# Will this change to a Trainium2 kernel pass its check?

The kernel runs 3 model parts in a row (vitl, musicgen, llama1b) on the 8 cores of one Trainium2 chip. It is written with Tile and Bass and kept as a source tree under src/, which a build step joins into one file. The check builds it, runs it in the instruction-level simulator with the race detector on, and compares the outputs with a reference. The source before the change passes.

## The change

~~~diff
--- a/src/common/consts.py
+++ b/src/common/consts.py
@@ -4,6 +4,7 @@
     def __init__(self, k):
         place = lambda name, shape, dtype=BF16: k.arena.place("const", name, shape, dtype)
         self.ident = place("ident", [128, 128])
+        self.eye24 = self.ident[0:OWN, 0:OWN]
         self.mask = place("mask", [TILE, TILE])
         self.sel = place("sel", [TILE, 2, OWN])
         self.sel12 = place("sel12", [TILE, 12])
--- a/src/common/owner.py
+++ b/src/common/owner.py
@@ -3,12 +3,17 @@
 from src.common.warm import OWN as OWN_WARM
 from src.common.warm import warm
 LR = (LEFT, RIGHT)
-def sum_rows(k, s, w, residual):
-    nc = k.nc
-    banks = [k.banks.of(w.h, 0, i)[0:OWN, :] for i in (0, 1)]
-    for bank, cols in zip(banks, LR):
-        for i, (lhsT, rows) in enumerate(residual):
-            nc.tensor.matmul(bank, lhsT=lhsT, rhs=rows[:, cols], start=i == 0, stop=False)
+def row_banks(k, w):
+    return [k.banks.of(w.h, 0, i)[0:OWN, :] for i in (0, 1)]
+def open_sums(k, name, w, residual):
+    with k.section(name) as s:
+        for bank, cols in zip(row_banks(k, w), LR):
+            for i, (lhsT, rows) in enumerate(residual):
+                ins = k.nc.tensor.matmul(bank, lhsT=lhsT, rhs=rows[:, cols], start=i == 0, stop=False)
+        s.pe(ins)
+        s.until(s.pe, k.banks.of(w.h, 0, 0), k.banks.of(w.h, 0, 1), *k.tensors_of(*(x for pair in residual for x in pair)))
+def sum_rows(k, s, w):
+    nc, banks = k.nc, row_banks(k, w)
     if OWN_WARM[w.h]:
         warm(k, s, k.banks.of(w.h, 1, 0), OWN_WARM[w.h])
         s.until(s.pe, k.banks.of(w.h, 1, 0))
@@ -25,37 +30,47 @@
         a = s.act(nc.scalar.activation(out=top[:, LR[i]], in_=banks[i], func=F.Copy))
     s.ends(s.act, top)
     return a
+def low_part(k, s, w, out, banks):
+    for bank, cols in zip(banks, LR):
+        s.dve(k.nc.vector.tensor_tensor(out=w.low[:, cols], in0=bank, in1=out[:, cols], op=A.subtract))
+    s.until(s.dve, w.low, out)
+    return s.dve.n
 def own_norm(k, s, w, out, banks, eps, low):
     nc, m = k.nc, w.moments
+    act, dve, pool = s.act, s.dve, s.pool
     nc.vector.wait_ge(s.pe.sem, s.pe.n)
-    stat = s.dve(nc.vector.bn_stats(out=m.raw[0:OWN, 0, :], in_=banks[0]))
-    pe, act, dve = s.pe, s.act, s.dve
-    top = top_part(k, s, out, banks, lambda i: (pe.sem, pe.n) if i else (dve.sem, stat))
+    stat = dve(nc.vector.bn_stats(out=m.raw[0:OWN, 0, :], in_=banks[0]))
+    pe = s.pe.sem, s.pe.n
+    top = top_part(k, s, out, banks, lambda i: pe if i else (dve.sem, stat))
     nc.vector.wait_ge(act.sem, top - 1)
-    s.dve(nc.vector.bn_stats(out=m.raw[0:OWN, 1, :], in_=banks[1]))
+    dve(nc.vector.bn_stats(out=m.raw[0:OWN, 1, :], in_=banks[1]))
     r, b = scales(k, s, m, OWN, eps)
+    norm = dict(func=F.Identity, bias=m.rs[0:OWN, 1:2], scale=m.rs[0:OWN, 0:1])
     if w.h:
-        nc.scalar.wait_ge(s.pool.sem, b)
-        s.act(nc.scalar.activation(out=w.yn[:, LEFT], in_=banks[0], func=F.Identity, bias=m.rs[0:OWN, 1:2], scale=m.rs[0:OWN, 0:1]))
-    else:
-        nc.vector.wait_ge(s.pool.sem, r)
-        nc.vector.wait_ge(act.sem, top)
-        s.dve(nc.vector.tensor_scalar(out=w.yn[:, LEFT], in0=banks[0], scalar1=m.mv[0:OWN, 0:1], scalar2=m.rs[0:OWN, 0:1], op0=A.subtract, op1=A.mult))
-        s.ends(s.dve, w.yn)
-        nc.scalar.wait_ge(s.pool.sem, b)
-    a = s.act(nc.scalar.activation(out=w.yn[:, RIGHT], in_=banks[1], func=F.Identity, bias=m.rs[0:OWN, 1:2], scale=m.rs[0:OWN, 0:1]))
-    s.ends(s.act, w.yn)
+        if low:
+            nc.vector.wait_ge(act.sem, top)
+            nc.scalar.wait_ge(dve.sem, low_part(k, s, w, out, banks))
+        nc.scalar.wait_ge(pool.sem, b)
+        for bank, cols in zip(banks, LR):
+            act(nc.scalar.activation(out=w.yn[:, cols], in_=bank, **norm))
+        s.ends(act, w.yn)
+        return
+    nc.vector.wait_ge(pool.sem, r)
+    nc.vector.wait_ge(act.sem, top)
+    dve(nc.vector.tensor_scalar(out=w.yn[:, LEFT], in0=banks[0], scalar1=m.mv[0:OWN, 0:1], scalar2=m.rs[0:OWN, 0:1], op0=A.subtract, op1=A.mult))
+    s.ends(dve, w.yn)
+    nc.scalar.wait_ge(pool.sem, b)
+    a = act(nc.scalar.activation(out=w.yn[:, RIGHT], in_=banks[1], **norm))
+    s.ends(act, w.yn)
     if low:
         nc.vector.wait_ge(act.sem, a)
-        s.dve(nc.vector.tensor_tensor(out=w.low[:, LEFT], in0=banks[0], in1=out[:, LEFT], op=A.subtract))
-        s.dve(nc.vector.tensor_tensor(out=w.low[:, RIGHT], in0=banks[1], in1=out[:, RIGHT], op=A.subtract))
-def own(k, name, w, residual, eps=None, low=False, out=None):
-    out = w.top if out is None else out
+        low_part(k, s, w, out, banks)
+def own(k, name, w, out, eps=None, low=False):
     with k.section(name) as s:
-        banks = sum_rows(k, s, w, residual)
+        banks = sum_rows(k, s, w)
         if eps is None:
-            pe, n = s.pe, s.pe.n
-            top_part(k, s, out, banks, lambda i: (pe.sem, n))
+            pe = s.pe.sem, s.pe.n
+            top_part(k, s, out, banks, lambda i: pe)
         else:
             own_norm(k, s, w, out, banks, eps, low)
             s.until(s.dve, *w.moments.all())
@@ -64,6 +79,4 @@
         for count in (s.act, s.dve):
             s.until(count, k.banks.of(w.h, 0, 0), k.banks.of(w.h, 0, 1))
         s.until(s.pe, *w.recv, k.consts.sel)
-        s.until(s.dve, *([w.low, out] if low else []))
-        s.until(s.pe, *k.tensors_of(*(x for pair in residual for x in pair), but=[out, w.low] if low else [out]))
 
--- a/src/common/warm.py
+++ b/src/common/warm.py
@@ -1,4 +1,4 @@
-OWN, MIX, FLIP = (0, 6), (0, 0), (8, 0)
+OWN, MIX, FLIP = (0, 0), (0, 0), (4, 0)
 def warm(k, s, bank, n):
     zero = k.consts.zero
     if n:
--- a/src/llama1b/gate.py
+++ b/src/llama1b/gate.py
@@ -3,14 +3,17 @@
 from src.llama1b.config import ROWS
 def gate(k, p):
     nc = k.nc
-    r = p.scale[:, 2:3]
     with k.section("llama_gate") as s:
         for i in range(16):
             for w, b in ((p.gate, 2), (p.up, 0)):
                 for h, cols in enumerate((LEFT, RIGHT)):
                     ins = nc.tensor.matmul(k.banks[b + h][0:ROWS, :], lhsT=p.hT[:, i, :], rhs=w[i // 4][:, i % 4, cols], start=i == 0, stop=i == 15)
-        n = s.pe(ins)
-        nc.scalar.wait_ge(s.pe.sem, n)
+        s.pe(ins)
+        s.until(s.pe, p.hT, *p.gate, *p.up, *k.banks.t[0:4])
+def hidden(k, p):
+    nc = k.nc
+    r = p.scale[:, 2:3]
+    with k.section("llama_hidden") as s:
         for h, cols in enumerate((LEFT, RIGHT)):
             a = s.act(nc.scalar.activation(out=p.act[:, cols], in_=k.banks[2 + h][0:ROWS, :], func=F.Silu, bias=0.0, scale=r))
             nc.vector.wait_ge(s.act.sem, a)
@@ -23,7 +26,7 @@
             n = s.pe(ins)
             nc.vector.wait_ge(s.pe.sem, n)
             s.dve(nc.vector.tensor_copy(out=p.hidT[:, 4 * h : 4 * h + 4, :].rearrange("p m t -> p (m t)"), in_=b[:, 0 : 4 * ROWS]))
-        s.until(s.pe, p.hT, p.hid, *p.gate, *p.up, k.consts.ident)
+        s.until(s.pe, p.hid, k.consts.ident)
         s.until(s.act, p.scale)
         s.until(s.dve, p.act, p.hidT, p.scale, *k.banks.t[0:4])
 
--- a/src/musicgen/own.py
+++ b/src/musicgen/own.py
@@ -1,12 +1,14 @@
-from src.common.owner import own
+from src.common.owner import open_sums, own
 from src.musicgen.config import EPS
-def after_attention(k, p, h, before):
-    w = k.half[h]
-    own(k, f"mg_own{h}", w, [(k.consts.ident[0:24, 0:24], before)], EPS, low=True)
+def open_input(k, p, h, rows):
+    open_sums(k, f"mg_open{h}", k.half[h], [(k.consts.eye24, rows)])
+def open_rows(k, name, h):
+    w, eye = k.half[h], k.consts.eye24
+    open_sums(k, f"mg_open_{name}{h}", w, [(eye, w.top), (eye, w.low)])
+def after_attention(k, p, h):
+    own(k, f"mg_own{h}", k.half[h], k.half[h].top, EPS, low=True)
 def after_cross(k, p, h):
-    w, eye = k.half[h], k.consts.ident[0:24, 0:24]
-    own(k, f"mg_own_cross{h}", w, [(eye, w.top), (eye, w.low)], EPS, low=True)
+    own(k, f"mg_own_cross{h}", k.half[h], k.half[h].top, EPS, low=True)
 def result(k, p, h):
-    w, eye = k.half[h], k.consts.ident[0:24, 0:24]
-    own(k, f"mg_out{h}", w, [(eye, w.top), (eye, w.low)])
+    own(k, f"mg_out{h}", k.half[h], k.half[h].top)
 
--- a/src/musicgen/prepare.py
+++ b/src/musicgen/prepare.py
@@ -2,7 +2,7 @@
 from src.common import fold
 from src.common.ops import F, group
 def source(k, p):
-    nc, bank = k.nc, k.banks[3]
+    nc, bank = k.nc, k.banks[2]
     with k.section("mg_source") as s:
         b = b16(bank)
         for j in range(6):
--- a/src/schedule.py
+++ b/src/schedule.py
@@ -41,92 +41,109 @@
     first, second = k.half
     x, llama = k.x, l.loads()
     enter(k, v, m, l, llama)
-    for w in k.half:
-        vitl_attn.rows(k, v, w.h)
-        vitl_attn.mix(k, v, w.h)
-        x.scatter_half(w)
+    vitl_attn.rows(k, v, 0)
+    vitl_attn.mix(k, v, 0)
+    x.scatter_half(first)
+    vitl_attn.rows(k, v, 1)
+    vitl_own.open_attention(k, v, 0)
     fold.products(k, "vitl_fold", [vitl_mlp.products(v)], 3)
+    mg_prepare.source(k, m)
     v.vec.widen()
     m.vec.widen()
     fold.biases(k, "vitl_fold_out", [vitl_mlp.products(v)], 3)
+    vitl_own.after_attention(k, v, 0)
+    x.normed(first)
     vitl_mlp.prepare(k, v)
-    for w in k.half:
-        vitl_own.after_attention(k, v, w.h)
-        x.normed(w)
+    fold.products(k, "mg_fold", mg_prepare.products(m), 3)
+    fold.biases(k, "mg_fold_out", mg_prepare.products(m), 3)
+    vitl_attn.mix(k, v, 1)
+    x.scatter_half(second)
     consts.preload(k, F.Sigmoid)
-    fold.products(k, "mg_fold", mg_prepare.products(m), 7)
-    k.stream.pump(m.loads()[9:], "mg_load_mlp", behind=[second.norm])
+    vitl_own.open_attention(k, v, 1)
+    k.stream.pump(m.loads()[9:10], "mg_load_up", behind=second.recv)
     vitl_mlp.up(k, v, 0)
+    vitl_own.after_attention(k, v, 1)
+    x.normed(second)
     vitl_mlp.down(k, v, 0)
     x.scatter_half(first)
-    fold.biases(k, "mg_fold_out", mg_prepare.products(m), 7)
     mg_prepare.scale(k, m, "wq", "g_a")
+    vitl_own.open_result(k, v, 0)
+    vitl_own.result(k, v, 0)
+    x.normed(first)
     vitl_mlp.up(k, v, 1)
     mg_prepare.scale(k, m, "wk", "g_a")
     vitl_mlp.down(k, v, 1)
     x.scatter_half(second)
     mg_prepare.scale(k, m, "wv", "g_a")
-    for w in k.half:
-        vitl_own.result(k, v, w.h)
-        x.normed(w)
     consts.preload(k, F.Exp)
-    mg_prepare.source(k, m)
+    k.stream.pump(m.loads()[10:] + llama[0:1], "mg_load_down", behind=second.recv)
+    mg_attn.heads(k, m, 0)
+    vitl_own.open_result(k, v, 1)
+    mg_attn.rows(k, m, 0)
+    vitl_own.result(k, v, 1)
+    x.normed(second)
+    mg_attn.mix(k, m, 0)
+    x.scatter_half(first)
     for w in k.half:
         x.result(w, v.y[w.h], w.rows, 6)
-    k.stream.pump(llama[0:2], "llama_load0", behind=[second.norm])
-    mg_attn.heads(k, m, 0)
-    mg_attn.rows(k, m, 0)
+    mg_own.open_input(k, m, 0, v.y[0])
     mg_attn.heads(k, m, 1)
-    mg_attn.mix(k, m, 0)
-    x.scatter_half(first)
+    mg_own.after_attention(k, m, 0)
+    x.normed(first)
     mg_attn.rows(k, m, 1)
     fold.products(k, "mg_fold_m", mg_prepare.later_products(m), 3)
     fold.biases(k, "mg_fold_m_out", mg_prepare.later_products(m), 3)
     mg_prepare.scale(k, m, "cq", "g_c")
     mg_attn.mix(k, m, 1)
     x.scatter_half(second)
-    for w in k.half:
-        mg_own.after_attention(k, m, w.h, v.y[w.h])
-        x.normed(w)
-    k.stream.pump(llama[2:4], "llama_load2", behind=[second.norm])
+    k.stream.pump(llama[1:3], "llama_load1", behind=second.recv)
     mg_cross.query(k, m, 0)
+    mg_own.open_input(k, m, 1, v.y[1])
     mg_cross.rows(k, m, 0)
-    mg_cross.query(k, m, 1)
+    mg_own.after_attention(k, m, 1)
+    x.normed(second)
     mg_cross.mix(k, m, 0)
     x.scatter_half(first)
+    mg_own.open_rows(k, "cross", 0)
+    mg_prepare.scale(k, m, "up", "g_m")
+    store(k, outs[0], 0, first.rows)
+    mg_own.after_cross(k, m, 0)
+    x.normed(first)
+    mg_cross.query(k, m, 1)
     mg_cross.rows(k, m, 1)
-    mg_prepare.scale(k, m, "up", "g_m")
+    store(k, outs[0], 1, second.rows)
     mg_cross.mix(k, m, 1)
     x.scatter_half(second)
-    store(k, outs[0], 0, first.rows)
-    store(k, outs[0], 1, second.rows)
-    for w in k.half:
-        mg_own.after_cross(k, m, w.h)
-        x.normed(w)
     consts.preload(k, F.Gelu_apprx_tanh)
-    k.stream.pump(llama[4:6], "llama_load4", behind=[second.norm])
+    mg_own.open_rows(k, "cross", 1)
+    k.stream.pump(llama[3:5], "llama_load3", behind=second.recv)
     mg_mlp.up(k, m, 0)
+    mg_own.after_cross(k, m, 1)
+    x.normed(second)
     mg_mlp.down(k, m, 0)
     x.scatter_half(first)
-    mg_mlp.up(k, m, 1)
     l.vec.widen()
+    mg_own.open_rows(k, "out", 0)
     mg_own.result(k, m, 0)
     x.result(first, first.top, first.rows1, 4)
+    mg_mlp.up(k, m, 1)
     mg_mlp.down(k, m, 1)
     x.scatter_half(second)
+    mg_own.open_rows(k, "out", 1)
     consts.preload(k, F.Silu)
     llama_rows.pick(k, l)
-    k.stream.pump(llama[6:12], "llama_load6", behind=[first.rows1])
+    k.stream.pump(llama[5:12], "llama_load5", behind=[first.rows1])
     llama_rows.flip(k, l)
     store(k, outs[1], 0, first.rows1)
     llama_rows.scale(k, l)
     llama_gate.gate(k, l)
     mg_own.result(k, m, 1)
     x.result(second, second.top, second.rows1, 4)
-    store(k, outs[1], 1, second.rows1)
+    llama_gate.hidden(k, l)
     for q in (0, 1):
         llama_down.down(k, l, q)
         x.scatter(q, l.send[q], l.recv[q])
+    store(k, outs[1], 1, second.rows1)
     for q in (0, 1):
         llama_down.own(k, l, q)
         x.gather(6 + q, l.y[q][:], l.all[:, q, :])
--- a/src/vitl/own.py
+++ b/src/vitl/own.py
@@ -1,10 +1,13 @@
-from src.common.owner import own
+from src.common.owner import open_sums, own
 from src.musicgen.config import EPS as NEXT_EPS
 from src.vitl.config import EPS
+def open_attention(k, p, h):
+    open_sums(k, f"vitl_open{h}", k.half[h], [(k.consts.eye24, p.xown[h]), (k.consts.ones[:], p.bo)])
 def after_attention(k, p, h):
-    eye, ones = k.consts.ident[0:24, 0:24], k.consts.ones[:]
-    own(k, f"vitl_own{h}", k.half[h], [(eye, p.xown[h]), (ones, p.bo)], EPS, low=True)
+    own(k, f"vitl_own{h}", k.half[h], k.half[h].top, EPS, low=True)
+def open_result(k, p, h):
+    w, eye = k.half[h], k.consts.eye24
+    open_sums(k, f"vitl_open_out{h}", w, [(eye, w.top), (eye, w.low), (k.consts.ones[:], p.bdown)])
 def result(k, p, h):
-    w, eye = k.half[h], k.consts.ident[0:24, 0:24]
-    own(k, f"vitl_out{h}", w, [(eye, w.top), (eye, w.low), (k.consts.ones[:], p.bdown)], NEXT_EPS, out=p.y[h])
+    own(k, f"vitl_out{h}", k.half[h], p.y[h], NEXT_EPS)
 
~~~

## Review

The diff moves mg_prepare.source in src/schedule.py from after the two x.normed gathers that follow vitl_own.result to a place before the first vitl_own.after_attention, and changes its bank from k.banks[3] to k.banks[2]. This look begins at src/musicgen/prepare.py, from that hunk: what does source write in bank 2, which tiles does it read, and what do products and later_products name?

~~~text
$ cat -n src/musicgen/prepare.py | sed -n '1,60p'
1	from src.common.banks import b16
2	from src.common import fold
3	from src.common.ops import F, group
4	def source(k, p):
5	    nc, bank = k.nc, k.banks[3]
6	    with k.section("mg_source") as s:
7	        b = b16(bank)
8	        for j in range(6):
9	            n = s.pe(nc.tensor.transpose(b[:, 128 * j : 128 * j + 128], p.mem[:, j::6], k.consts.ident[:]))
10	        nc.scalar.wait_ge(s.pe.sem, n)
11	        n = s.act(nc.scalar.activation(out=p.memT[:].rearrange("p j t -> p (j t)"), in_=b[:, 0:768], func=F.Copy))
12	        nc.tensor.wait_ge(s.act.sem, n)
13	        group(k, s, bank[:, 0:128], [(p.ck[:, j, :], p.memT[:, j, :]) for j in range(6)])
14	        n = group(k, s, bank[:, 128:256], [(p.memT[:, j, :], p.cv[:, j, :]) for j in range(6)])
15	        nc.vector.wait_ge(s.pe.sem, n)
16	        s.dve(nc.vector.tensor_copy(out=p.kT[:], in_=bank[:, 0:128]))
17	        s.dve(nc.vector.tensor_copy(out=p.v[:], in_=bank[:, 128:256]))
18	        s.dve(nc.vector.memset(p.zero[:], 0.0))
19	        s.rest(p.mem, p.memT, p.ck, p.cv, p.kT, p.v, p.zero, k.consts.ident, bank)
20	def products(p):
21	    return [([p.wq, p.wk, p.wv], p.vec, "b_a", p.bias, None), ([p.cq], p.vec, "b_c", p.cbias, None)]
22	def later_products(p):
23	    return [([p.up], p.vec, "b_m", p.ubias, None)]
24	def scale(k, p, name, gain):
25	    fold.scale(k, f"mg_scale_{name}", [getattr(p, name)], p.vec, gain)
~~~

Source writes transposes and two product groups into its bank and copies kT and v out; its section ends with rest over that bank, mem, ck, cv and others. The lines name the products as wq, wk, wv and cq. The diff changes the last argument of fold.products and fold.biases from 7 to 3 for mg_fold. This look asks which bank that number selects and how long its contents must live between products and biases.

~~~text
$ cat -n src/common/fold.py | sed -n '1,60p'
1	from src.common.ops import A, group
2	def products(k, name, parts, bank):
3	    bank = k.banks[bank]
4	    with k.section(name) as s:
5	        col = 0
6	        for weights, vec, bias, out, more in parts:
7	            for w in weights:
8	                for m in range(w.shape[2] // 128):
9	                    group(k, s, bank[:, col : col + 1], [(w[:, j, 128 * m : 128 * m + 128], vec.bf16(bias)[:, j : j + 1]) for j in range(8)])
10	                    col += 1
11	            s.until(s.pe, *weights, vec.raw)
12	        s.until(s.pe, bank)
13	def biases(k, name, parts, bank):
14	    nc, bank, col = k.nc, k.banks[bank], 0
15	    with k.section(name) as s:
16	        for weights, vec, bias, out, more in parts:
17	            src = bank[:, col : col + out.shape[1]]
18	            col += out.shape[1]
19	            if more is None:
20	                s.dve(nc.vector.tensor_copy(out=out[:], in_=src))
21	            else:
22	                s.dve(nc.vector.tensor_tensor(out=out[:], in0=src, in1=more, op=A.add))
23	                s.until(s.dve, *k.tensors_of(more))
24	            s.ends(s.dve, out)
25	        s.until(s.dve, bank)
26	def scale(k, name, weights, vec, gain):
27	    with k.section(name) as s:
28	        for w in weights:
29	            for j in range(8):
30	                s.dve(k.nc.vector.tensor_scalar(out=w[:, j, :], in0=w[:, j, :], scalar1=vec[gain][:, j : j + 1], scalar2=None, op0=A.mult))
31	            s.ends(s.dve, w)
32	        s.until(s.dve, vec.wide)
~~~

Both functions use the bank given by number, here 3, and release it with until; weights and vec.raw are held until the tensor engine is done. Hazard one: bank 3 or bank 2 between products and biases may be shared with a half's attention or own sums now that they interleave. From k.banks.of in the owner.py hunk: how are banks mapped, and who uses each one in src?

~~~text
$ grep -rnE banks src
src/vitl/mlp.py:30:        s.until(s.dve, p.bup, *p.gate, *k.banks.half(h))
src/vitl/enter.py:1:from src.common.banks import b16
src/vitl/enter.py:39:            warm(k, s, k.banks[2 * c], WARM[c])
src/vitl/enter.py:40:            lo, hi = (b16(k.banks[2 * c + i]) for i in (0, 1))
src/vitl/enter.py:53:        s.until(s.dve, p.hT, p.first.wide, *k.banks.t[0:6:2])
src/vitl/enter.py:54:        s.until(s.act, p.hT, p.first.wide, *k.banks.t[1:6:2])
src/vitl/enter.py:60:            warm(k, s, k.banks.of(h, 0, 1), HEADS_WARM)
src/vitl/enter.py:64:        s.until(s.dve, w.qT, w.kT, p.cols.wide, k.banks.of(h, 0, 1))
src/vitl/enter.py:65:        s.until(s.act, w.v, k.banks.of(h, 1, 1))
src/musicgen/cross.py:13:        s.until(s.dve, w.qT, p.cbias, k.banks.of(h, 0, 1))
src/musicgen/mlp.py:15:        s.until(s.act, p.ubias, *k.banks.half(h))
src/musicgen/attn.py:14:        s.until(s.dve, w.qT, w.kT, p.bias, k.banks.of(h, 0, 1))
src/musicgen/attn.py:15:        s.until(s.act, w.v, k.banks.of(h, 1, 1))
src/musicgen/prepare.py:1:from src.common.banks import b16
src/musicgen/prepare.py:5:    nc, bank = k.nc, k.banks[3]
src/common/flip.py:1:from src.common.banks import b16
src/common/flip.py:6:    warm(k, s, k.banks.of(w.h, 0, 0), FLIP[w.h])
src/common/flip.py:8:        bank = b16(k.banks.of(w.h, t, 0))
src/common/flip.py:20:    s.ends(s.dve, w.hT, k.banks.of(w.h, 0, 0))
src/common/flip.py:21:    s.ends(s.act, w.hT, k.banks.of(w.h, 1, 0))
src/common/mix.py:1:from src.common.banks import b16
src/common/mix.py:9:    warm(k, s, k.banks.of(w.h, 0, 1), MIX[w.h])
src/common/mix.py:12:        bank, vs = k.banks.of(w.h, t, 1), values(t)
src/common/mix.py:28:    bank, n = b16(k.banks.of(w.h, t, 0)), vs[0][1]
src/common/mix.py:41:    left, right = k.banks.of(w.h, t, 0), k.banks.of(w.h, t, 1)
src/common/owner.py:8:    banks = [k.banks.of(w.h, 0, i)[0:OWN, :] for i in (0, 1)]
src/common/owner.py:9:    for bank, cols in zip(banks, LR):
src/common/owner.py:13:        warm(k, s, k.banks.of(w.h, 1, 0), OWN_WARM[w.h])
src/common/owner.py:14:        s.until(s.pe, k.banks.of(w.h, 1, 0))
src/common/owner.py:16:        for bank, cols in zip(banks, LR):
src/common/owner.py:20:    return banks
src/common/owner.py:21:def top_part(k, s, top, banks, done):
src/common/owner.py:25:        a = s.act(nc.scalar.activation(out=top[:, LR[i]], in_=banks[i], func=F.Copy))
src/common/owner.py:28:def own_norm(k, s, w, out, banks, eps, low):
src/common/owner.py:31:    stat = s.dve(nc.vector.bn_stats(out=m.raw[0:OWN, 0, :], in_=banks[0]))
src/common/owner.py:33:    top = top_part(k, s, out, banks, lambda i: (pe.sem, pe.n) if i else (dve.sem, stat))
src/common/owner.py:35:    s.dve(nc.vector.bn_stats(out=m.raw[0:OWN, 1, :], in_=banks[1]))
src/common/owner.py:39:        s.act(nc.scalar.activation(out=w.yn[:, LEFT], in_=banks[0], func=F.Identity, bias=m.rs[0:OWN, 1:2], scale=m.rs[0:OWN, 0:1]))
src/common/owner.py:43:        s.dve(nc.vector.tensor_scalar(out=w.yn[:, LEFT], in0=banks[0], scalar1=m.mv[0:OWN, 0:1], scalar2=m.rs[0:OWN, 0:1], op0=A.subtract, op1=A.mult))
src/common/owner.py:46:    a = s.act(nc.scalar.activation(out=w.yn[:, RIGHT], in_=banks[1], func=F.Identity, bias=m.rs[0:OWN, 1:2], scale=m.rs[0:OWN, 0:1]))
(75 lines in all)
~~~

The printed 40 of 75 lines show owner, flip, mix and warm reaching banks through k.banks.of(h, t, i), but not the map from that to a number. owner.py uses of(h, 0, 0) and of(h, 0, 1); the warm in owner.py uses of(h, 1, 0). Following the import of src.common.banks: which numbers are these, and how does b16 view them?

~~~text
$ cat -n src/common/banks.py | sed -n '1,40p'
1	from src.common.ops import BF16, F32
2	class Banks:
3	    def __init__(self, nc):
4	        self.t = [nc.alloc_psum_tensor(f"bank{i}", [128, 512], F32) for i in range(8)]
5	    def of(self, half, tile, i):
6	        return self.t[4 * half + 2 * tile + i]
7	    def half(self, half):
8	        return self.t[4 * half : 4 * half + 4]
9	    def __getitem__(self, i):
10	        return self.t[i]
11	def b16(bank):
12	    return bank[:].bitcast(BF16)
~~~

The second hazard is how a section and until, ends and rest order accesses: from k.section in the diff, where are section, until, ends, rest, pump and the stream defined in src, and where is the section's ordering built?

~~~text
$ grep -rnE '^\s*(def|class) (section|until|ends|rest|pump|tensors_of|place|loads|normed|scatter_half|result|wait|preload|__init__|Section|Stream|Arena|Count|of|all|group|store|scatter|gather|__enter__|__exit__|half)\b' src
src/vitl/plan.py:5:    def __init__(self, k):
src/vitl/plan.py:27:    def loads(self):
src/vitl/own.py:7:def result(k, p, h):
src/musicgen/plan.py:4:    def __init__(self, k):
src/musicgen/plan.py:22:    def loads(self):
src/musicgen/own.py:9:def result(k, p, h):
src/schedule.py:25:def store(k, out, h, rows):
src/common/norm.py:3:    def __init__(self, k, region, name):
src/common/norm.py:7:    def all(self):
src/common/arena.py:38:class Arena:
src/common/arena.py:39:    def __init__(self, nc):
src/common/arena.py:41:    def place(self, region, name, shape, dtype, at=None):
src/common/work.py:4:    def __init__(self, k, h):
src/common/core.py:6:class Count:
src/common/core.py:7:    def __init__(self, sem):
src/common/core.py:13:class Section:
src/common/core.py:14:    def __init__(self, core, name):
src/common/core.py:19:    def __enter__(self):
src/common/core.py:23:    def ends(self, count, *tensors):
src/common/core.py:25:    def until(self, count, *tensors):
src/common/core.py:27:    def rest(self, *tensors):
src/common/core.py:29:    def __exit__(self, *exc):
src/common/core.py:35:    def __init__(self, tc, ins, outs):
src/common/core.py:40:    def section(self, name):
src/common/core.py:42:    def tensors_of(self, *views, but=()):
src/common/banks.py:3:    def __init__(self, nc):
src/common/banks.py:5:    def of(self, half, tile, i):
src/common/banks.py:7:    def half(self, half):
src/common/stream.py:3:class Stream:
src/common/stream.py:4:    def __init__(self, core):
src/common/stream.py:7:    def pump(self, loads, name, depth=RING, behind=()):
src/common/consts.py:4:    def __init__(self, k):
src/common/consts.py:16:    def all(self):
src/common/consts.py:49:def preload(k, func):
src/common/vectors.py:3:    def __init__(self, k, layer, spec):
src/common/vectors.py:26:    def __init__(self, k, layer, spec):
src/common/ops.py:12:def group(k, s, out, pairs):
src/common/exchange.py:4:    def __init__(self, core, outs):
src/common/exchange.py:12:    def scatter(self, slot, part, out, rows=12):
src/common/exchange.py:16:    def gather(self, slot, rows, out):
(47 lines in all)
~~~

banks.py lines 5 to 10 place of(h, t, i) at bank 4h + 2t + i, so open sums of half 0 lie in banks 0 and 1, those of half 1 in banks 4 and 5, while source moves to bank 2 and the folds to bank 3, both in the other tile of half 0. The grep pointed to src/common/core.py. What orders two sections, and do the counters in a section restart?

~~~text
$ cat -n src/common/core.py | sed -n '1,60p'
1	from concourse import mybir
2	from src.common.arena import Arena
3	from src.common.banks import Banks
4	ENGINES = ("pe", "act", "dve", "pool", "sp")
5	SETS = 8
6	class Count:
7	    def __init__(self, sem):
8	        self.sem, self.n = sem, 0
9	    def __call__(self, ins, by=1):
10	        ins.then_inc(self.sem, by)
11	        self.n += by
12	        return self.n
13	class Section:
14	    def __init__(self, core, name):
15	        self.core, self.name, self.done, self.last = core, name, {}, []
16	        turn = core.turn % SETS
17	        core.turn += 1
18	        self.counts = self.pe, self.act, self.dve, self.pool, self.sp = [Count(s) for s in core.sets[turn]]
19	    def __enter__(self):
20	        self.guard = self.core.tc.tile_critical(name=self.name, done=self.done)
21	        self.guard.__enter__()
22	        return self
23	    def ends(self, count, *tensors):
24	        self.done.setdefault((count.sem, count.n), []).extend(t[:] for t in tensors)
25	    def until(self, count, *tensors):
26	        self.last.append((count, tensors))
27	    def rest(self, *tensors):
28	        self.last += [(count, tensors) for count in self.counts]
29	    def __exit__(self, *exc):
30	        for count, tensors in [*self.last, *((count, ()) for count in self.counts)]:
31	            if count.n:
32	                self.done.setdefault((count.sem, count.n), []).extend(t[:] for t in tensors)
33	        return self.guard.__exit__(*exc)
34	class Core:
35	    def __init__(self, tc, ins, outs):
36	        self.tc, self.nc, self.ins, self.outs = tc, tc.nc, ins, outs
37	        self.arena, self.banks = Arena(tc.nc), Banks(tc.nc)
38	        self.sets = [[tc.alloc_semaphore(f"s{i}_{e}") for e in ENGINES] for i in range(SETS)]
39	        self.turn = 0
40	    def section(self, name):
41	        return Section(self, name)
42	    def tensors_of(self, *views, but=()):
43	        found = {v.tensor.name: v.tensor for v in (x[:] for x in views)}
44	        for t in but:
45	            found.pop(t[:].tensor.name, None)
46	        return list(found.values())
~~~

The diff moves many calls in src/schedule.py. This look asks for the unchanged head of that file and the order of its calls: what do store and the stream pumps hold, and what order did the moved calls have before?

~~~text
$ cat -n src/schedule.py | sed -n '1,66p'
1	import concourse.bass as bass
2	from concourse import mybir
3	from src.common import consts, fold
4	from src.common.core import Core
5	from src.common.exchange import Exchange
6	from src.common.ops import BF16, F
7	from src.common.stream import Stream
8	from src.common.work import Half
9	from src.llama1b import down as llama_down
10	from src.llama1b import gate as llama_gate
11	from src.llama1b import rows as llama_rows
12	from src.llama1b.plan import Plan as LlamaPlan
13	from src.musicgen import attn as mg_attn
14	from src.musicgen import cross as mg_cross
15	from src.musicgen import mlp as mg_mlp
16	from src.musicgen import own as mg_own
17	from src.musicgen import prepare as mg_prepare
18	from src.musicgen.plan import Plan as MgPlan
19	from src.vitl import attn as vitl_attn
20	from src.vitl import enter as vitl_enter
21	from src.vitl import mlp as vitl_mlp
22	from src.vitl import own as vitl_own
23	from src.vitl.plan import Plan as VitlPlan
24	E = mybir.EngineType
25	def store(k, out, h, rows):
26	    for t in (0, 1):
27	        at = 96 * (2 * h + t)
28	        k.nc.sync.dma_start(out=out[at : at + 96, :], in_=rows[:, t, :])
29	def run(tc, ins, outs):
30	    k = Core(tc, ins, outs)
31	    k.ds = bass.ds
32	    k.stream = Stream(k)
33	    k.half = [Half(k, h) for h in (0, 1)]
34	    k.flipT = [k.arena.place("flipT", f"flipT{t}", [128, 768], BF16) for t in (0, 1)]
35	    v, m, l = VitlPlan(k), MgPlan(k), LlamaPlan(k)
36	    k.x = Exchange(k, [t for w in k.half for t in (*w.recv, w.norm, w.rows, w.rows1)])
37	    with tc.manual_schedule(engines={E.Activation, E.DVE, E.Pool, E.SP}):
38	        stages(k, v, m, l, outs)
39	    k.x.close()
40	def stages(k, v, m, l, outs):
41	    first, second = k.half
42	    x, llama = k.x, l.loads()
43	    enter(k, v, m, l, llama)
44	    for w in k.half:
45	        vitl_attn.rows(k, v, w.h)
46	        vitl_attn.mix(k, v, w.h)
47	        x.scatter_half(w)
48	    fold.products(k, "vitl_fold", [vitl_mlp.products(v)], 3)
49	    v.vec.widen()
50	    m.vec.widen()
51	    fold.biases(k, "vitl_fold_out", [vitl_mlp.products(v)], 3)
52	    vitl_mlp.prepare(k, v)
53	    for w in k.half:
54	        vitl_own.after_attention(k, v, w.h)
55	        x.normed(w)
56	    consts.preload(k, F.Sigmoid)
57	    fold.products(k, "mg_fold", mg_prepare.products(m), 7)
58	    k.stream.pump(m.loads()[9:], "mg_load_mlp", behind=[second.norm])
59	    vitl_mlp.up(k, v, 0)
60	    vitl_mlp.down(k, v, 0)
61	    x.scatter_half(first)
62	    fold.biases(k, "mg_fold_out", mg_prepare.products(m), 7)
63	    mg_prepare.scale(k, m, "wq", "g_a")
64	    vitl_mlp.up(k, v, 1)
65	    mg_prepare.scale(k, m, "wk", "g_a")
66	    vitl_mlp.down(k, v, 1)
~~~

The diff adds behind=second.recv and splits m.loads()[9:] into [9:10] and [10:] plus llama loads. The grep pointed to src/common/stream.py. This look asks how pump orders the loads, and what behind does with a list such as recv.

~~~text
$ cat -n src/common/stream.py | sed -n '1,50p'
1	RING = 12
2	PIECE = 1024
3	class Stream:
4	    def __init__(self, core):
5	        self.core, self.next = core, 0
6	        self.ring = [core.tc.alloc_semaphore(f"load{i}") for i in range(RING)]
7	    def pump(self, loads, name, depth=RING, behind=()):
8	        nc, tc = self.core.nc, self.core.tc
9	        sems = [self.ring[(self.next + i) % RING] for i in range(depth)]
10	        self.next += depth
11	        done, raised = {}, dict.fromkeys(sems, 0)
12	        with tc.tile_critical(name=name, done=done):
13	            if behind:
14	                nc.sync.keepalive_nop([nc.sync.lower_ap(t[:]) for t in behind])
15	            for i, (tensor, dst, src) in enumerate(piece for load in loads for piece in pieces(*load)):
16	                sem = sems[i % depth]
17	                if raised[sem]:
18	                    nc.sync.wait_ge(sem, raised[sem])
19	                raised[sem] += 16
20	                nc.sync.dma_start(out=dst, in_=src).then_inc(sem, 16)
21	                done[(sem, raised[sem])] = [tensor[:], *(t[:] for t in behind)]
22	def pieces(tensor, src):
23	    shape = tensor.shape
24	    cols = min(PIECE, shape[-1])
25	    if len(shape) == 2:
26	        for at in range(0, shape[1], cols):
27	            yield tensor, tensor[:, at : at + cols], src[:, at : at + cols]
28	        return
29	    rows = PIECE // cols
30	    for j in range(0, shape[1], rows):
31	        end = min(j + rows, shape[1])
32	        for at in range(0, shape[2], cols):
33	            yield tensor, tensor[:, j:end, at : at + cols], src[:, j:end, at : at + cols]
~~~

core.py lines 16 to 18 rotate 8 semaphore sets; schedule.py line 37 lists Activation, DVE, Pool and SP for manual order; pump issues its DMAs piece by piece, waits on a ring semaphore before using it again, and puts a keepalive_nop on the behind tensors first. Third hazard: open_rows out 1 holds partial sums in banks 4 and 5 across llama pick, flip, scale and gate. Fourth: moved tiles may share arena bytes. Which numbered banks do the llama files use?

~~~text
$ grep -rnE 'banks|bank =|bank,|place\(|place =|loads\(|def |wait_ge' src/llama1b
src/llama1b/down.py:3:def down(k, p, q):
src/llama1b/down.py:7:            bank = k.banks[2 * q + h][0:ROWS, :]
src/llama1b/down.py:12:                ins = nc.tensor.matmul(bank, lhsT=lhsT, rhs=rhs, start=i == 0, stop=i == len(pairs) - 1)
src/llama1b/down.py:15:                nc.scalar.wait_ge(s.pe.sem, n)
src/llama1b/down.py:16:                s.act(nc.scalar.activation(out=p.send[q][:, cols], in_=bank, func=F.Copy))
src/llama1b/down.py:18:                nc.vector.wait_ge(s.pe.sem, n)
src/llama1b/down.py:21:        s.until(s.act, p.send[q], k.banks[2 * q])
src/llama1b/down.py:22:        s.until(s.dve, p.send[q], k.banks[2 * q + 1])
src/llama1b/down.py:23:def own(k, p, q):
src/llama1b/down.py:27:            bank = k.banks[4 + 2 * q + h][0:12, :]
src/llama1b/down.py:28:            n = s.pe(nc.tensor.matmul(bank, lhsT=k.consts.sel12[:], rhs=p.recv[q][:, cols], start=True, stop=True))
src/llama1b/down.py:30:                nc.scalar.wait_ge(s.pe.sem, n)
src/llama1b/down.py:31:                s.act(nc.scalar.activation(out=p.y[q][:, cols], in_=bank, func=F.Copy))
src/llama1b/down.py:33:                nc.vector.wait_ge(s.pe.sem, n)
src/llama1b/down.py:36:        s.until(s.act, p.y[q], k.banks[4 + 2 * q])
src/llama1b/down.py:37:        s.until(s.dve, p.y[q], k.banks[5 + 2 * q])
src/llama1b/rows.py:3:def pick(k, p):
src/llama1b/rows.py:6:def flip(k, p):
src/llama1b/rows.py:10:            bank = k.banks[q]
src/llama1b/rows.py:13:            (nc.vector if q == 0 else nc.scalar).wait_ge(s.pe.sem, n)
src/llama1b/rows.py:25:        s.until(s.dve, p.vec.wide, k.banks[0])
src/llama1b/rows.py:26:        s.until(s.act, p.vec.wide, k.banks[1])
src/llama1b/rows.py:27:def scale(k, p):
src/llama1b/rows.py:31:        nc.vector.wait_ge(s.act.sem, n)
src/llama1b/rows.py:33:        nc.gpsimd.wait_ge(s.dve.sem, n)
src/llama1b/gate.py:1:from src.common.banks import b16
src/llama1b/gate.py:4:def gate(k, p):
src/llama1b/gate.py:11:                    ins = nc.tensor.matmul(k.banks[b + h][0:ROWS, :], lhsT=p.hT[:, i, :], rhs=w[i // 4][:, i % 4, cols], start=i == 0, stop=i == 15)
src/llama1b/gate.py:13:        nc.scalar.wait_ge(s.pe.sem, n)
src/llama1b/gate.py:15:            a = s.act(nc.scalar.activation(out=p.act[:, cols], in_=k.banks[2 + h][0:ROWS, :], func=F.Silu, bias=0.0, scale=r))
src/llama1b/gate.py:16:            nc.vector.wait_ge(s.act.sem, a)
src/llama1b/gate.py:17:            d = s.dve(nc.vector.scalar_tensor_tensor(out=p.hid[:, cols], in0=k.banks[h][0:ROWS, :], scalar=r, in1=p.act[:, cols], op0=A.mult, op1=A.mult))
src/llama1b/gate.py:18:            nc.tensor.wait_ge(s.dve.sem, d)
src/llama1b/gate.py:19:            b = b16(k.banks[2 + h])
src/llama1b/gate.py:24:            nc.vector.wait_ge(s.pe.sem, n)
src/llama1b/gate.py:28:        s.until(s.dve, p.act, p.hidT, p.scale, *k.banks.t[0:4])
src/llama1b/plan.py:5:    def __init__(self, k):
src/llama1b/plan.py:8:        pieces = lambda n, shape: [a.place(f"llama_{n}", f"llama_{n}{i}", shape, BF16, at=8192 * i) for i in range(4)]
src/llama1b/plan.py:10:        hid = lambda name, shape, dtype=BF16: a.place("llama_hid", f"l_{name}", shape, dtype)
src/llama1b/plan.py:16:        self.y = [a.place("probs", f"l_y{q}", [12, 1024], BF16, at=0) if q == 0 else hid("y1", [12, 1024]) for q in (0, 1)]
(43 lines in all)
~~~

This look follows src/common/arena.py, which the grep and the import in core.py pointed to: which regions overlap in bytes, and does Arena refuse or allow two live tiles at one offset?

~~~text
$ cat -n src/common/arena.py | sed -n '1,70p'
1	from src.common.ops import BF16, F32
2	SIZE = {BF16: 2, F32: 4}
3	BASE, END = 16512, 229344
4	KB = 1024
5	WEIGHTS = {
6	    "vitl_wq": 2 * KB, "vitl_wk": 2 * KB, "vitl_wv": 2 * KB, "vitl_wo": 2 * KB,
7	    "vitl_up": 8 * KB, "vitl_down": 8 * KB,
8	    "mg_wq": 2 * KB, "mg_wk": 2 * KB, "mg_wv": 2 * KB, "mg_wo": 2 * KB,
9	    "mg_cq": 2 * KB, "mg_ck": 1536, "mg_cv": 1536, "mg_co": 2 * KB,
10	    "mg_up": 8 * KB, "mg_down": 8 * KB,
11	    "llama_gate": 32 * KB, "llama_up": 32 * KB, "llama_down": 32 * KB,
12	}
13	WORK = {
14	    "norm": 4 * 2 * KB,
15	    "hT": 2 * 3 * KB,
16	    "send": 4 * 2 * KB,
17	    "recv": 4 * 2 * KB,
18	    "probs": 4 * 1536,
19	    "flipT": 2 * 1536,
20	    "heads": 3840,
21	    "own": 4 * 2 * KB,
22	    "const": 4 * KB,
23	}
24	def _ends(start, sizes):
25	    out = {}
26	    for name, size in sizes.items():
27	        out[name] = (start, start + size)
28	        start += size
29	    return out, start
30	PLAN, _w = _ends(0, WEIGHTS)
31	_work, _top = _ends(_w, WORK)
32	PLAN |= _work
33	PLAN["vitl_entry"] = PLAN["llama_down"]
34	PLAN["vitl_rows"] = (PLAN["llama_down"][0] + 6 * KB, PLAN["llama_down"][0] + 14 * KB)
35	PLAN["mg_rows"] = (PLAN["mg_wq"][0], PLAN["mg_wo"][1])
36	PLAN["llama_hid"] = (PLAN["vitl_up"][0], PLAN["vitl_down"][1])
37	assert BASE + _top <= END, BASE + _top - END
38	class Arena:
39	    def __init__(self, nc):
40	        self.nc, self.used = nc, {}
41	    def place(self, region, name, shape, dtype, at=None):
42	        lo, hi = PLAN[region]
43	        size = SIZE[dtype]
44	        for n in shape[1:]:
45	            size *= n
46	        if at is None:
47	            at = self.used.get(region, 0)
48	            self.used[region] = at + (size + 31) // 32 * 32
49	        assert lo + at + size <= hi, (region, name, at, size, hi - lo)
50	        return self.nc.alloc_sbuf_tensor_at(name, list(shape), dtype, offset=BASE + lo + at)
~~~

The llama lines place flip in banks 0 and 1, gate in banks 0 to 3 and down in banks 0 to 3, none in banks 4 and 5 before llama own. arena.py lines 33 to 36 overlay vitl_entry, vitl_rows, mg_rows and llama_hid. From the moved source: where does src/musicgen/plan.py place mem, memT, kT, v and zero, and which loads are m.loads()[9:]?

~~~text
$ cat -n src/musicgen/plan.py | sed -n '1,50p'
1	from src.common.ops import BF16, F32
2	from src.common.vectors import Vectors, over_channels
3	class Plan:
4	    def __init__(self, k):
5	        a, ins = k.arena, k.ins
6	        self.ins = {n.removeprefix("musicgen_"): ins[n] for n in ins if n.startswith("musicgen_")}
7	        self.wq, self.wk, self.wv, self.cq = (a.place(f"mg_{n}", f"mg_{n}", [128, 8, 128], BF16) for n in ("wq", "wk", "wv", "cq"))
8	        self.ck, self.cv = (a.place(f"mg_{n}", f"mg_{n}", [128, 6, 128], BF16) for n in ("ck", "cv"))
9	        self.wo, self.co = (a.place(f"mg_{n}", f"mg_{n}", [128, 1024], BF16) for n in ("wo", "co"))
10	        self.up = a.place("mg_up", "mg_up", [128, 8, 512], BF16)
11	        self.down = a.place("mg_down", "mg_down", [128, 4, 1024], BF16)
12	        self.mem = a.place("vitl_entry", "mem", [128, 768], BF16)
13	        self.memT = a.place("vitl_entry", "memT", [128, 6, 128], BF16)
14	        self.kT = a.place("heads", "mem_kT", [128, 128], BF16)
15	        self.v = a.place("heads", "mem_v", [128, 128], BF16)
16	        self.bias = a.place("const", "mg_bias", [128, 3], F32)
17	        self.cbias = a.place("const", "mg_cbias", [128, 1], F32)
18	        self.ubias = a.place("const", "mg_ubias", [128, 4], F32)
19	        self.zero = a.place("const", "mg_zero", [128, 1], F32)
20	        names = ("g_a", "b_a", "g_c", "b_c", "g_m", "b_m")
21	        self.vec = Vectors(k, "mg", [(n, over_channels(self.ins[n][:])) for n in names])
22	    def loads(self):
23	        i = self.ins
24	        t = lambda n, j=8: i[n][:, :].rearrange("(p j) e -> p j e", j=j)
25	        return [(self.mem, i["mem"][:, :]), (self.ck, t("w_ck", 6)), (self.cv, t("w_cv", 6)),
26	                (self.wq, t("w_q")), (self.wk, t("w_k")), (self.wv, t("w_v")), (self.wo, i["w_o"][:, :]),
27	                (self.cq, t("w_cq")), (self.co, i["w_co"][:, :]),
28	                (self.up, t("w_up")), (self.down, i["w_down"][:, :].rearrange("(m p) e -> p m e", p=128))]
~~~

mem and memT lie in vitl_entry; kT and v in heads; m.loads()[9:] is up, then down. Which vitl tiles share vitl_rows is not shown and stays open. The diff interleaves the scatters and gathers of the halves. Following src/common/exchange.py, printed by the earlier grep: do slots, semaphores or waits of the two halves meet, and what guards a peer's write into recv, norm or rows?

~~~text
$ cat -n src/common/exchange.py | sed -n '1,70p'
1	GROUP = [list(range(8))]
2	SLOTS = 8
3	class Exchange:
4	    def __init__(self, core, outs):
5	        self.core = core
6	        self.guard = core.tc.collective(replica_groups=GROUP, sems=SLOTS, shared_outs=[o[:] for o in outs])
7	        self.cc = self.guard.__enter__()
8	    def close(self):
9	        self.guard.__exit__(None, None, None)
10	    def _arrives(self, slot, inc, out):
11	        self.cc.wait_inc(self.cc.sems[slot], inc, acquire=[out[:]])
12	    def scatter(self, slot, part, out, rows=12):
13	        inc = self.cc.remote_dma_broadcast_einops(
14	            out[:], part[:], remote_sem=self.cc.sems[slot], rearrange="R (S i) f -> S (R i) f", sizes={"i": rows})
15	        self._arrives(slot, inc, out)
16	    def gather(self, slot, rows, out):
17	        inc = self.cc.remote_dma_broadcast_einops(
18	            out, rows, remote_sem=self.cc.sems[slot], repeat="R i f -> S (R i) f")
19	        self._arrives(slot, inc, out)
20	    def scatter_half(self, w):
21	        for t in (0, 1):
22	            self.scatter(2 * w.h + t, w.send[t], w.recv[t])
23	    def gather_half(self, slot, w, rows, out):
24	        inc = self.cc.remote_dma_broadcast_einops(
25	            out[:], rows[:], remote_sem=self.cc.sems[slot + w.h], repeat="R (t i) f -> S (R i) t f", sizes={"t": 2})
26	        self._arrives(slot + w.h, inc, out)
27	    def normed(self, w):
28	        self.gather_half(4, w, w.yn, w.norm)
29	    def result(self, w, rows, out, slot):
30	        self.gather_half(slot, w, rows, out)
~~~

exchange.py lines 20 to 30 give each half its own slots: scatters 0 and 1 for half 0, 2 and 3 for half 1, and for a gather its slot number plus the half, so normed uses 4 for half 0 and 5 for half 1; a receipt acquires its destination. The lines do not show what the collective does about a peer that has not finished reading. That guard, the users of vitl_rows, the Tile treatment of sections and the rotation of semaphore sets remain open.

## Verdict

1. The change opens the residual sums in sections of their own, interleaves the halves, moves mg_source and mg_fold earlier and splits gate.
2. Banks: banks.py line 6 gives 4h + 2t + i. Open sums use 0, 1 or 4, 5. Source, now between vitl_fold and its biases, uses bank 2 instead of 3. mg_fold uses bank 3 only after vitl_fold_out has read it, and bank 7 is left to half 1. Closed for these.
3. The last open sums, in banks 4 and 5, span pick, flip, scale and gate. llama rows.py line 10 and the gate use banks 0 to 3. Closed. Not all of the other bank users between open and own were read in full.
4. Sums formerly shared one section; now both sections name the same banks, so Tile likely orders them. own_norm still waits for pe before reading; low_part follows the wait on top, which follows the sums that read w.top and w.low.
5. Gate and hidden: banks 0 to 3 pass between sections; the mg result between them uses 4 and 5.
6. Exchange: slots differ by half. What guards a peer's early write was not read: open, likely safe.
7. Memory: mem and memT lie in vitl_entry, and source now reads them earlier, before the row gathers. The users of vitl_rows and the 8 rotating semaphore sets stay open. Weighed together, a pass is likely.

Forecast: passes.

## The check

~~~text
tile_stack_vitl_musicgen_llama1b.py: 38 modules, 1252 lines
Relative error of output 0 in the simulator: 3.859e-03
Relative error of output 1 in the simulator: 5.946e-03
Relative error of output 2 in the simulator: 6.979e-03
1 passed
~~~

## What the pass rests on

The check passed, with relative errors of 3.859e-03, 5.946e-03 and 6.979e-03. Schedule now places mg_source between vitl_fold and vitl_fold_out. What does the check report when source goes back to bank 3?

In the changed schedule vitl_fold writes its bias products into columns of bank 3, then mg_source runs, then vitl_fold_out reads those columns from bank 3. Bank 2 in source keeps the products intact. With bank 3, source overwrites columns 0 to 255 with its key and value products. Both sections name the same tensor, so the accesses are likely ordered, and the read finds initialised bytes of the right tensor but of the wrong product. The ViT-L MLP bias should then be wrong, and the error should spread to the outputs that depend on it.

~~~diff
--- a/src/musicgen/prepare.py
+++ b/src/musicgen/prepare.py
@@ -2,7 +2,7 @@
 from src.common import fold
 from src.common.ops import F, group
 def source(k, p):
-    nc, bank = k.nc, k.banks[2]
+    nc, bank = k.nc, k.banks[3]
     with k.section("mg_source") as s:
         b = b16(bank)
         for j in range(6):
~~~

Wrong values are likely: the build should succeed, no race should be reported, and the comparison with the reference should fail at output 0, because the folded ViT-L bias should hold key or value products of mg_source.

~~~text
tile_stack_vitl_musicgen_llama1b.py: 38 modules, 1252 lines
Relative error of output 0 in the simulator: 6.654e-01
Relative error of output 1 in the simulator: 8.438e-01
Relative error of output 2 in the simulator: 8.451e-01
E   AssertionError: relative error 6.653699e-01 > 2e-2 in output 0
E   assert 0.6653698718989873 < 0.02
1 failed
~~~

## Why

In src/schedule.py the change places mg_prepare.source between fold.products for vitl_fold, which writes its sums into bank 3, and fold.biases for vitl_fold_out, which reads them from bank 3. It also moves source in src/musicgen/prepare.py from bank 3 to bank 2, so its transposes and products leave those sums alone. With all its edits the check passed. With only that bank set back to 3, it failed on values, with relative error 6.654e-01 in output 0 against a limit of 2e-2. The two runs isolate this bank choice; they do not isolate the split sums, the gate split, the exchange order or the rotating semaphore sets.

In these runs, the values held when mg_source did not write bank 3 between vitl_fold and vitl_fold_out, and failed when it did.

Read before the verdict: src/musicgen/prepare.py:1-60, src/common/fold.py:1-60, src/common/banks.py:1-40, src/common/core.py:1-60, src/schedule.py:1-66, src/common/stream.py:1-50, src/common/arena.py:1-70, src/musicgen/plan.py:1-50, src/common/exchange.py:1-70.
